# Will this change to a Trainium2 kernel pass its check?

The kernel runs 4 model parts in a row (deberta, fastc, griffin, zamba) on the 8 cores of one Trainium2 chip. It is written with Tile and Bass and kept as a source tree under src/, which a build step joins into one file. The check builds it, runs it in the instruction-level simulator with the race detector on, and compares the outputs with a reference. The source before the change passes.

## The change

~~~diff
--- /dev/null
+++ b/src/common/spread.py
@@ -0,0 +1,11 @@
+from src.common.window import ROWS
+def rows(g, table, pieces, outs, picked, spread_a, spread_d):
+    nc = g.nc
+    for lane, cols, bank, at in pieces:
+        out = g.arena.bank(bank)[0:ROWS, at : at + cols.stop - cols.start]
+        nc.tensor.matmul(out, lhsT=g.c.pick[:, lane, 0:ROWS], rhs=table[:, cols], start=True, stop=True).then_inc(picked, 1)
+    for engine, src, out, count in outs:
+        on, copy, sem = (nc.scalar, nc.scalar.copy, spread_a) if engine == "act" else (nc.vector, nc.vector.tensor_copy, spread_d)
+        on.wait_ge(picked, count)
+        copy(out, src).then_inc(sem, 1)
+
--- a/src/common/stream.py
+++ b/src/common/stream.py
@@ -25,8 +25,12 @@
         load(g, n, g.loads[n], calm)
 def free(g, n, reader):
     reader.then_inc(g.ring.freed[n % TURNS], 1)
-def sent(g, source):
-    g.nc.sync.clobber_nop([g.nc.sync.lower_ap(source)])
+def sent(g, us):
+    sp, issued = g.nc.sync, g.sem.pool[3]
+    with g.tc.tile_critical(name="sent", done={(issued, 1): []}):
+        g.nc.gpsimd.nop().then_inc(issued, 1)
+        sp.wait_ge(issued, 1)
+        sp.nop(cycle_cnt=int(us * 1200))
 def arrived(g, first):
     first.then_inc(g.ring.calm, 1)
 def load(g, n, pieces, calm):
--- a/src/deberta/load.py
+++ b/src/deberta/load.py
@@ -1,9 +1,9 @@
 import concourse.bass as bass
 from src.common import stream, window
 from src.common.arena import BF16, P, WEIGHTS, recut
-from src.common.window import ROWS
+from src.common.consts import LANES
 from src.deberta.config import E, FC, KC
-from src.deberta.plan import B_A, B_DOWN, B_O, B_UP, G_A, W_DOWN, W_O, W_QKV, W_UP
+from src.deberta.plan import B_A, B_DOWN, B_O, B_UP, G_A, W_DOWN, W_O, W_QKV, W_UP, WIDE
 RAW = 3 * E * KC
 def first(g):
     d, act = g.deberta, g.nc.scalar
@@ -32,14 +32,9 @@
         nc.gpsimd.memset(t, 0.0)
     items = [(d.far_b[:], hankel(g, d.far_b, 1, 384 - 384 * odd)), g.c.core()]
     items += [(d.xr[at : at + n, :], w("x")[bass.ds(first, n), :]) for first, n, at in window.pieces(g.c.pid)]
-    items += [(d.flat[lane : lane + 1, :], w(n)[:].unsqueeze(0)) for n, lane in (("b_o", B_O), ("b_down", B_DOWN))]
+    items += [(d.flat[LANES[i] : LANES[i] + 1, :], w(n)[:].unsqueeze(0)) for n, i in {"b_o": B_O, "b_down": B_DOWN, **WIDE}.items()]
     stream.bring(g, "de_small", g.sem.small[7], nc.sync, items)
     stream.feed(g, W_O, W_UP + 2)
-def late(g):
-    d = g.deberta
-    stream.sent(g, d.mixt[:])
-    items = [(d.wide[0:ROWS, i, :], g.ins["deberta_" + n][:].unsqueeze(0).partition_broadcast(ROWS)) for i, n in enumerate(("g_a", "b_a", "g_m", "b_m"))]
-    stream.bring(g, "de_wide", g.sem.small[4], g.nc.sync, items)
 def hankel(g, out, row, first):
     far = g.ins["deberta_pos_bias"]
     view = far[row : row + 1, bass.ds(first, P)] if isinstance(row, int) else far[bass.ds(row, 1), bass.ds(first, P)]
--- a/src/deberta/mix.py
+++ b/src/deberta/mix.py
@@ -1,16 +1,20 @@
-from src.common import clock, norms, stream
+from src.common import clock, norms, spread, stream
 from src.common.window import ROWS
 from src.deberta.config import D, EPS, KC
-from src.deberta.plan import B_A, B_O, G_A, W_O
+from src.deberta.plan import B_A, B_O, G_A, W_O, WIDE
 LEFT, RIGHT = slice(0, 512), slice(512, 768)
 def sums(g):
     return g.arena.bank(0)[0:ROWS, :], g.arena.bank(1)[0:ROWS, 0:256]
 def run(g):
     nc, d, arena = g.nc, g.deberta, g.arena
-    summed, s = g.sem.pe[0], g.sem.norm
+    summed, picked, s = *g.sem.pe[:2], g.sem.norm
+    spread_a, spread_d = g.sem.act[0], g.sem.dve[0]
     left, right = sums(g)
     done = {
         (summed, 2): [d.mixr[:], d.w_o[:], d.flat[:], d.xr[:], g.c.pick[:]],
+        (picked, 8): [],
+        (spread_a, 3): [d.wide[:], *arena.held(2, 4)],
+        (spread_d, 3): [d.wide[:], *arena.held(3, 5, 7)],
         (s.tallied, 4): [d.bn[:]],
         (s.rooted, 1): [g.c.root[:]],
         (s.shifted, 1): [d.mv[:]],
@@ -21,19 +25,33 @@
         (s.fed_a, 2): [d.x1t[:], *arena.held(5)],
     }
     with g.tc.tile_critical(name="de_mix", done=done):
-        add_up(g, (left, right), summed)
+        add_up(g, (left, right), summed, picked, spread_a, spread_d)
         norms.moments(g, 0, ((left, (summed, 1)), (right, (summed, 2))), d.bn, d.mv, EPS)
         norms.centre(g, 0, (("dve", left, d.cen[:, LEFT]), ("act", right, d.cen[:, RIGHT])), d.mv)
         clock.keep(g, 6, 7)
         parts = ((range(0, 4), 4, (s.centred_d, 1), "dve"), (range(4, 6), 5, (s.centred_a, 1), "act"))
         norms.flip(g, 0, d.cen[:], parts, d.x1t, d.cols[:, G_A : G_A + KC], d.cols[:, B_A : B_A + KC])
-def add_up(g, outs, summed):
+def wide(g, picked, spread_a, spread_d):
+    d, arena = g.deberta, g.arena
+    n = [WIDE[v] for v in ("g_a", "b_a", "g_m", "b_m")]
+    pieces = [(n[0], LEFT, 2, 0), (n[1], LEFT, 3, 0), (n[2], LEFT, 4, 0), (n[3], LEFT, 5, 0)]
+    pieces += [(n[i], RIGHT, 2 + 5 * (i // 2), i % 2 * 256) for i in range(4)]
+    bank = lambda b: arena.bank(b)[0:ROWS, :]
+    both = lambda b: bank(b).rearrange("t (i f) -> t i f", i=2)
+    out = lambda i: d.wide[0:ROWS, i, LEFT]
+    spread.rows(g, d.flat, pieces[:4], [("act", bank(2), out(0), 1), ("dve", bank(3), out(1), 2), ("act", bank(4), out(2), 3), ("dve", bank(5), out(3), 4)], picked, spread_a, spread_d)
+    g.nc.tensor.wait_ge(spread_a, 1)
+    spread.rows(g, d.flat, pieces[4:], [("act", both(2), d.wide[0:ROWS, 0:2, RIGHT], 6), ("dve", both(7), d.wide[0:ROWS, 2:4, RIGHT], 8)], picked, spread_a, spread_d)
+def add_up(g, outs, summed, picked, spread_a, spread_d):
     pe, d = g.nc.tensor, g.deberta
     for out, cols in zip(outs, (LEFT, RIGHT)):
         pe.matmul(out, lhsT=g.c.eye[0:ROWS, 0:ROWS], rhs=d.xr[:, cols], start=True, stop=False)
     bias = lambda out, cols: pe.matmul(out, lhsT=g.c.pick[:, B_O, 0:ROWS], rhs=d.flat[:, cols], start=False, stop=cols is RIGHT)
     bias(outs[0], LEFT)
-    clock.keep(g, 6, 24)
+    wide(g, picked, spread_a, spread_d)
+    clock.keep(g, 6, 16)
+    pe.wait_ge(spread_a, 3)
+    pe.wait_ge(spread_d, 3)
     for out, cols in zip(outs, (LEFT, RIGHT)):
         for r in range(8):
             last = pe.matmul(out, lhsT=d.mixr[:, r, :], rhs=d.w_o[:, r * D + cols.start : r * D + cols.stop], start=False, stop=cols is LEFT and r == 7)
--- a/src/deberta/plan.py
+++ b/src/deberta/plan.py
@@ -3,6 +3,7 @@
 from src.common.window import LEFT, RIGHT, ROWS
 from src.deberta.config import D, E, FC, KC, T
 B_O, B_DOWN = 0, 1
+WIDE = {"g_a": 2, "b_a": 3, "g_m": 4, "b_m": 5}
 B_Q, B_K, B_V, G_A, B_A, B_UP = 0, 1, 2, 3, 9, 15
 COLS = 39
 W_QKV, W_O, W_UP, W_DOWN = 0, 1, 2, 5
--- a/src/fastc/load.py
+++ b/src/fastc/load.py
@@ -3,8 +3,8 @@
 from src.common.arena import P
 from src.common.consts import LANES
 from src.common.window import OWN, ROWS
-from src.fastc.config import KC, REACH, TAPS
-from src.fastc.plan import COLS, FLAT, NCOLS, TAP
+from src.fastc.config import D, KC, REACH, TAPS
+from src.fastc.plan import COLS, FLAT, NCOLS, TAP, WIDE
 def run(g):
     f = g.fastc
     g.nc.gpsimd.memset(f.flat[:], 0.0)
@@ -16,8 +16,8 @@
         items += [(f.turn[at : at + n, i, :], w(name)[bass.ds(first, n), :]) for i, name in enumerate(("cos", "sin"))]
     stream.bring(g, "fc_small", g.sem.small[8], g.nc.sync, items)
 def late(g):
-    f = g.fastc
-    items = [(f.wide[0:ROWS, i, :], g.ins["fastc_" + n][:].unsqueeze(0).partition_broadcast(ROWS)) for i, n in enumerate(("g_out", "b_out"))]
+    flat = g.deberta.flat
+    items = [(flat[LANES[i] : LANES[i] + 1, 0:D], g.ins["fastc_" + n][:].unsqueeze(0)) for n, i in WIDE.items()]
     stream.bring(g, "fc_wide", g.sem.small[1], g.nc.sync, items)
 def prepare(g):
     nc, f = g.nc, g.fastc
--- a/src/fastc/plan.py
+++ b/src/fastc/plan.py
@@ -7,6 +7,7 @@
 COLS |= {"b_f1up": TAP + TAPS * KC, "b_f2up": TAP + TAPS * KC + FC, "b_pw1": TAP + TAPS * KC + 2 * FC}
 NCOLS = COLS["b_pw1"] + 2 * KC
 FLAT = {n: i for i, n in enumerate(("b_f1down", "b_q", "b_k", "b_v", "b_f2down", "b_o", "b_pw2"))}
+WIDE = {"g_out": 2, "b_out": 3}
 F1_UP, F1_DOWN, W_QKV, W_MID, W_PW2, F2_UP, F2_DOWN = 8, 10, 12, 13, 14, 15, 17
 CONSTS = {
     "rows": (0, [P, P], BF16),
--- a/src/fastc/project.py
+++ b/src/fastc/project.py
@@ -1,10 +1,10 @@
 from concourse import mybir
-from src.common import stream
+from src.common import spread, stream
 from src.common.arena import BF16
 from src.common.window import MINE, ROWS
 from src.fastc.config import D, EPS2, KC, STREAM
 from src.fastc.half import fed, norm, norm_done
-from src.fastc.plan import FLAT, W_PW2, W_QKV
+from src.fastc.plan import FLAT, W_PW2, W_QKV, WIDE
 ALU = mybir.AluOpType
 Q, K, V = range(3)
 def keys(g):
@@ -35,6 +35,7 @@
     made, turned = g.sem.pe[:2]
     filed = g.sem.act[0]
     spun, doubled = g.sem.dve[:2]
+    picked, spread_a = g.sem.pe[2], g.sem.act[1]
     w, w_pw2 = stream.slot(g, W_QKV), stream.slot(g, W_PW2)
     done = {
         (doubled, 1): [w_pw2[:]],
@@ -42,6 +43,8 @@
         (spun, 4): [f.by[:], f.turn[:], *arena.held(2)],
         (turned, 1): [f.qk[:], g.c.eye[:]],
         (filed, 2): [f.qz[:], *arena.held(5)],
+        (picked, 2): [g.deberta.flat[:]],
+        (spread_a, 2): [f.wide[:], *arena.held(0, 4)],
     }
     with g.tc.tile_critical(name="fc_queries", done=done):
         make(g, Q, 2, made, None)
@@ -51,6 +54,9 @@
         for i in range(2):
             lanes = slice(i * 64, i * 64 + 64)
             nc.scalar.copy(f.qz[lanes, i::2, :], out[lanes]).then_inc(filed, 1)
+        pieces = [(i, slice(0, D), bank, 0) for i, bank in zip(WIDE.values(), (0, 4))]
+        outs = [("act", arena.bank(bank)[0:ROWS, :], f.wide[0:ROWS, i, :], i + 1) for i, bank in enumerate((0, 4))]
+        spread.rows(g, g.deberta.flat, pieces, outs, picked, spread_a, None)
         nc.vector.tensor_scalar(w_pw2[:, 0 : KC * D], w_pw2[:, 0 : KC * D], 2.0, None, ALU.mult).then_inc(doubled, 1)
 def make(g, n, bank, made, waits):
     pe, f, w = g.nc.tensor, g.fastc, stream.slot(g, W_QKV)
--- a/src/schedule.py
+++ b/src/schedule.py
@@ -42,11 +42,11 @@
     with Exchange(g.tc, de_sends.heads_outs(g)) as x:
         de_attend.run(g)
         de_sends.heads(g, x)
+    stream.sent(g, 1.0)
     g.c.picks()
     fc_load.clear(g)
     gr_load.clear(g)
     tables.fetch(g, ACT.Gelu_apprx_tanh)
-    de_load.late(g)
     de_mix.run(g)
     stream.feed(g, 5, 11)
     fc_load.prepare(g)
@@ -57,6 +57,7 @@
 def fastc(g):
     fc_half.run(g, 1)
     tables.fetch(g, ACT.Exp)
+    fc_load.late(g)
     za_load.run(g)
     with Exchange(g.tc, fc_sends.keys_outs(g) + de_sends.rows_outs(g)) as x:
         fc_project.keys(g)
@@ -64,9 +65,7 @@
         de_sends.rows(g, x, 2)
     fc_project.queries(g)
     fc_attend.run(g)
-    stream.feed(g, 15, 18, 2)
-    fc_load.late(g)
-    stream.feed(g, 19, 22, 2)
+    stream.feed(g, 15, 22, 2)
     tables.fetch(g, ACT.Sigmoid)
     fc_conv.run(g)
     stream.feed(g, 23, 24)
~~~

## Review

The change replaces broadcast loads by matmuls from flat rows and rewrites stream.sent as a critical section. What is the order of the stages in src/schedule.py, before and after the points where the change moves the late loads and sent?

~~~text
$ cat -n src/schedule.py | sed -n '1,80p'
1	from concourse import mybir
2	from src.common import stream, tables
3	from src.common.arena import BF16, WORK
4	from src.common.consts import Consts
5	from src.common.exchange import Exchange
6	from src.common.window import OWN
7	from src.deberta import attend as de_attend, ffn as de_ffn, load as de_load, mix as de_mix, plan as de_plan, project as de_project, sends as de_sends
8	from src.fastc import attend as fc_attend, close as fc_close, conv as fc_conv, half as fc_half, load as fc_load, plan as fc_plan, project as fc_project, sends as fc_sends
9	from src.griffin import enter as gr_enter, load as gr_load, mlp as gr_mlp, plan as gr_plan, recur as gr_recur, rows as gr_rows, sends as gr_sends
10	from src.zamba import close as za_close, enter as za_enter, load as za_load, mix as za_mix, plan as za_plan, sends as za_sends
11	ACT = mybir.ActivationFunctionType
12	def place(g):
13	    g.loads = de_plan.loads(g.ins) | fc_plan.loads(g.ins) | gr_plan.loads(g.ins)
14	    shift = lambda plan, by: {n: (at + by, *rest) for n, (at, *rest) in plan.items()}
15	    fc_at = max(de_plan.END, za_plan.END)
16	    gr_at = fc_at + fc_plan.END
17	    work = gr_at + gr_plan.END
18	    lay = lambda name, consts, at, plan: g.arena.lay(name, shift(consts, at) | shift(plan, work), WORK)
19	    g.deberta = lay("de", de_plan.CONSTS, 0, de_plan.WORK)
20	    g.fastc = lay("fc", fc_plan.CONSTS, fc_at, fc_plan.WORK)
21	    g.griffin = lay("gr", gr_plan.CONSTS, gr_at, gr_plan.WORK)
22	    g.zamba = lay("za", za_plan.CONSTS, 0, za_plan.WORK)
23	    dram = lambda name, shape: g.nc.dram_tensor(name, shape, BF16)
24	    g.y_all = [dram("y0_all", [8, OWN, 768]), dram("y1_all", [8, OWN, 512]), dram("y2_all", [512, 8, 128])]
25	def run(g):
26	    place(g)
27	    g.c = Consts(g.nc, g.arena)
28	    g.c.index()
29	    de_load.first(g)
30	    g.c.made()
31	    g.loads |= za_plan.loads(g.ins, g.c.pid)
32	    de_load.slots(g)
33	    de_load.run(g)
34	    deberta(g)
35	    fastc(g)
36	    griffin(g)
37	    zamba(g)
38	def deberta(g):
39	    de_project.run(g)
40	    g.c.turned()
41	    fc_load.run(g)
42	    with Exchange(g.tc, de_sends.heads_outs(g)) as x:
43	        de_attend.run(g)
44	        de_sends.heads(g, x)
45	    g.c.picks()
46	    fc_load.clear(g)
47	    gr_load.clear(g)
48	    tables.fetch(g, ACT.Gelu_apprx_tanh)
49	    de_load.late(g)
50	    de_mix.run(g)
51	    stream.feed(g, 5, 11)
52	    fc_load.prepare(g)
53	    de_ffn.run(g)
54	    stream.feed(g, 12, 14)
55	    gr_load.run(g)
56	    tables.fetch(g, ACT.Silu)
57	def fastc(g):
58	    fc_half.run(g, 1)
59	    tables.fetch(g, ACT.Exp)
60	    za_load.run(g)
61	    with Exchange(g.tc, fc_sends.keys_outs(g) + de_sends.rows_outs(g)) as x:
62	        fc_project.keys(g)
63	        fc_sends.keys(g, x)
64	        de_sends.rows(g, x, 2)
65	    fc_project.queries(g)
66	    fc_attend.run(g)
67	    stream.feed(g, 15, 18, 2)
68	    fc_load.late(g)
69	    stream.feed(g, 19, 22, 2)
70	    tables.fetch(g, ACT.Sigmoid)
71	    fc_conv.run(g)
72	    stream.feed(g, 23, 24)
73	    fc_half.run(g, 2)
74	    stream.feed(g, 25, 27)
75	def griffin(g):
76	    gr_load.prepare(g)
77	    tables.fetch(g, ACT.Gelu_apprx_tanh)
78	    with Exchange(g.tc, gr_sends.u_outs(g) + fc_sends.rows_outs(g)) as x:
79	        fc_close.run(g)
80	        gr_enter.scale(g)
~~~

The schedule gives the order at lines 38-74, and lines 15-22 lay the deberta and zamba constants both from offset 0 and all the WORK plans from one common offset. Where do deberta flat and wide lie, and are they in CONSTS or WORK?

~~~text
$ cat -n src/deberta/plan.py | sed -n '1,75p'
1	from src.common.arena import BF16, F32, P
2	from src.common.stream import cols, rows
3	from src.common.window import LEFT, RIGHT, ROWS
4	from src.deberta.config import D, E, FC, KC, T
5	B_O, B_DOWN = 0, 1
6	B_Q, B_K, B_V, G_A, B_A, B_UP = 0, 1, 2, 3, 9, 15
7	COLS = 39
8	W_QKV, W_O, W_UP, W_DOWN = 0, 1, 2, 5
9	CONSTS = {
10	    "rows": (0, [40, P], BF16),
11	    "cols": (256, [P, 40], F32),
12	    "far_a": (416, [P, 1408], BF16),
13	    "far_b": (3232, [P, 1024], BF16),
14	    "flat": (5280, [P, D], BF16),
15	    "wide": (6816, [P, 4, D], BF16),
16	    "xr": (12960, [ROWS, D], BF16),
17	}
18	END = 14496
19	WORK = {
20	    "x0": (0, [P, 2, D], BF16),
21	    "x1": (3072, [P, 2, D], BF16),
22	    "x2": (6144, [P, 2, D], BF16),
23	    "pt": (0, [P, 2, 6, 384], BF16),
24	    "xt": (9216, [P, KC, T], BF16),
25	    "hid": (9216, [P, FC, ROWS], BF16),
26	    "hi": (14400, [ROWS, D], BF16),
27	    "lo": (15936, [ROWS, D], BF16),
28	    "w": (18432, [P, 3, KC, P], BF16),
29	    "res": (18432, [ROWS, D], F32),
30	    "qt": (23040, [P, T], BF16),
31	    "qb": (24576, [P, 384], BF16),
32	    "cen": (23040, [ROWS, D], BF16),
33	    "ka": (25344, [P, T], BF16),
34	    "x1t": (25344, [P, KC, ROWS], BF16),
35	    "v": (26880, [P, 6, P], BF16),
36	    "y": (26880, [ROWS, D], BF16),
37	    "p": (37088, [P, 3, T], BF16),
38	    "diag": (31488, [P, 2, P], BF16),
39	    "stat": (32000, [P, 9, 4], F32),
40	    "mixt": (32160, [P, LEFT + T + RIGHT], BF16),
41	    "mixr": (33728, [P, 8, ROWS], BF16),
42	    "bn": (35456, [ROWS, 2, 6], F32),
43	    "mv": (35520, [ROWS, 4], F32),
44	    "kb": (35552, [P, T], BF16),
45	}
46	def loads(ins):
47	    w = lambda n: ins["deberta_w_" + n]
48	    out = {}
49	    heads = w("o")[:, :].rearrange("(i h e) n -> e i h n", i=4, h=3)
50	    out[W_O] = [(j * D, heads[:, :, h, :], lane, 2 * D) for j in range(2) for h, lane in ((2 * j, 0), (1, E))]
51	    for i in range(3):
52	        out[W_UP + i] = [(0, cols(w("up"), 1024 * i, 1024))]
53	        out[W_DOWN + i] = [(0, rows(w("down"), 8 * i, 8 * i + 8))]
54	    return out
~~~

Schedule line 22 lays the zamba constants from offset 0, the same as deberta. Which zamba tiles could share bytes with deberta flat?

~~~text
$ cat -n src/zamba/plan.py | sed -n '1,80p'
1	import concourse.bass as bass
2	from src.common.arena import BF16, F32, P
3	from src.common.stream import rows
4	from src.zamba.config import BLOCKS, COLS, HEADS, K, T, TAPS, V
5	G_A, G_O, TAP = 0, 16, 20
6	U_COLS = 1024
7	NCOLS = TAP + TAPS * BLOCKS
8	W_Z, W_U, W_O = 28, 30, 32
9	CONSTS = {
10	    "rows": (0, [64, P], BF16),
11	    "cols": (256, [P, NCOLS], F32),
12	    "skip": (448, [P, HEADS], BF16),
13	    "head": (480, [HEADS, 2], BF16),
14	    "rate": (512, [HEADS, 2], F32),
15	    "raw_dt": (544, [P, 2 * K, HEADS], BF16),
16	    "w_dt": (672, [P, K, HEADS], BF16),
17	    "tri": (736, [P, P], F32),
18	    "ones": (1248, [P, P], F32),
19	    "sel": (1760, [HEADS, HEADS, P], F32),
20	    "one": (3808, [HEADS, T], F32),
21	    "taps": (4832, [P, BLOCKS, TAPS, P], BF16),
22	}
23	END = 10976
24	WORK = {
25	    "scale": (0, [P, T], F32),
26	    "sq": (1024, [P, T], F32),
27	    "sums": (2048, [P, 2], F32),
28	    "all_sums": (2080, [P, 8, 2], F32),
29	    "root": (2144, [P, 2], F32),
30	    "diag": (2176, [P, 2, P], F32),
31	    "dt": (3200, [HEADS, 2, T], F32),
32	    "step": (5248, [HEADS, T], F32),
33	    "by": (6272, [P, 2, 2, HEADS], F32),
34	    "link": (6336, [P, T + 128], F32),
35	    "fade": (7872, [P, HEADS, T + 128], F32),
36	    "w": (14016, [P, 2, T + 128], BF16),
37	    "v": (15552, [P, HEADS, 2, P], BF16),
38	    "m": (18944, [P, 2, T], F32),
39	    "sq2": (20992, [P, HEADS, T], BF16),
40	    "mg0": (23040, [P, T], BF16),
41	    "mg1": (23552, [P, T], BF16),
42	    "mg2": (24064, [P, T], BF16),
43	    "mg3": (24576, [P, T], BF16),
44	    "x": (25088, [P, 2, COLS], BF16),
45	    "y0": (26112, [P, COLS], BF16),
46	    "y1": (26624, [P, COLS], BF16),
47	    "sums2": (27136, [P, 2], F32),
48	    "all_sums2": (27168, [P, 8, 2], F32),
49	    "root2": (27232, [P, 2], F32),
50	    "h": (29184, [P, 8, T], BF16),
51	    "all_y0": (29184, [P, 8, COLS], BF16),
52	    "all_y1": (33280, [P, 8, COLS], BF16),
53	    "raw": (33280, [P, BLOCKS, 3 + T], BF16),
54	    "u": (36416, [P, BLOCKS, T], BF16),
55	    "gate": (39488, [P, HEADS, T], BF16),
56	    "out0": (43296, [P, 8, COLS], BF16),
57	    "out1": (47392, [P, 8, COLS], BF16),
58	    "outs0": (51488, [P, 8, COLS], BF16),
59	    "outs1": (55584, [P, 8, COLS], BF16),
60	}
61	def loads(ins, pid):
62	    w = lambda n: ins["zamba_w_" + n]
63	    out = {}
64	    for h in range(2):
65	        out[W_Z + h] = [(i * 4 * 512, rows(w("z"), i * K + 4 * h, i * K + 4 * h + 4)) for i in range(2)]
66	        out[W_U + h] = []
67	        for i in range(2):
68	            part = rows(w("u"), i * K + 4 * h, i * K + 4 * h + 4)
69	            first = i * 4 * U_COLS
70	            out[W_U + h] += [(first, part[:, :, bass.ds(pid * 512, 512)], 0, U_COLS), (first + 512, part[:, :, V:], 0, U_COLS)]
71	        out[W_O + h] = [(0, rows(w("o"), 2 * h, 2 * h + 2))]
72	    return out
~~~

Deberta flat takes bytes 5280 to 6816 of CONSTS, inside zamba taps from 4832. The change reads pick with lanes 0 to 5 and stores rows at partitions LANES[i]. What are LANES and pick, and how many lanes do they hold?

~~~text
$ cat -n src/common/consts.py | sed -n '1,80p'
1	import concourse.bass as bass
2	import numpy as np
3	from src.common.arena import BF16, CONSTS, F32, P
4	from src.common.window import LEFT, OWN, POSITIONS, ROWS
5	EDGE = 0
6	TABLE = ROWS
7	LANES = (0, 1, 2, 3, 4, 32, 33)
8	def core_table():
9	    t = np.zeros((8, TABLE), np.float32)
10	    for c in range(8):
11	        for i in range(ROWS):
12	            t[c, EDGE + i] = 0 <= OWN * c - LEFT + i < POSITIONS
13	    return t
14	class Consts:
15	    def __init__(self, nc, arena):
16	        self.nc = nc
17	        put = lambda name, shape, dtype=BF16: arena.place(CONSTS, name, shape, dtype)
18	        flip = np.eye(P, dtype=np.float32)
19	        eye, self.flipped = nc.inline_tensor(flip, name="eye_c"), nc.inline_tensor(flip[::-1].copy(), name="anti_c")
20	        self.eye32, self.anti32 = put("eye32", [P, P], F32), put("anti32", [P, P], F32)
21	        nc.scalar.dma_start(out=self.eye32[:], in_=eye[:, :])
22	        self.eye, self.anti, self.eye2 = (put(name, [P, P]) for name in ("eye", "anti", "eye2"))
23	        self.ones = put("ones", [P, 512])
24	        nc.gpsimd.memset(self.ones[:], 1.0)
25	        self.pick = put("pick", [P, len(LANES), P])
26	        self.warm = put("warm", [1, 1], F32)
27	        self.twice = put("twice", [P, 1], F32)
28	        self.root = put("root", [P, 1], F32)
29	        self.table = put("table", [P, TABLE], F32)
30	    def index(self):
31	        nc = self.nc
32	        self.pid, self.pid_of = nc.sync.partition_id(), {nc.vector: nc.vector.partition_id(), nc.gpsimd: nc.gpsimd.partition_id()}
33	    def made(self):
34	        nc = self.nc
35	        nc.scalar.dma_start(out=self.anti32[:], in_=self.flipped[:, :])
36	        nc.vector.tensor_copy(self.eye[:], self.eye32[:])
37	        nc.gpsimd.memset(self.warm[:], 0.0)
38	        nc.gpsimd.memset(self.twice[:], 1.0)
39	        nc.gpsimd.memset(self.twice[32:64, :], 2.0)
40	        nc.gpsimd.memset(self.root[:], -0.5)
41	    def core(self):
42	        core = self.nc.inline_tensor(core_table(), name="core_c")
43	        return self.table[:], core[bass.ds(self.pid, 1), :].partition_broadcast(P)
44	    def turned(self):
45	        self.nc.gpsimd.tensor_copy(self.anti[:], self.anti32[:])
46	    def picks(self):
47	        dve = self.nc.vector
48	        for first, count in ((0, 5), (5, 2)):
49	            lane = LANES[first]
50	            rows = self.eye[:, lane : lane + count].unsqueeze(2).to_broadcast([P, count, P])
51	            dve.tensor_copy(self.pick[:, first : first + count, :], rows)
52	        dve.tensor_scalar_mul(self.eye2[:], self.eye[:], 2.0)
~~~

LANES is (0, 1, 2, 3, 4, 32, 33), so WIDE indices 2 to 5 mean partitions 2, 3, 4 and 32. The one hazard named so far is the overlap of flat and taps. The name sem.pool[3] is used by the new sent. How are the semaphores made and grouped, and who else uses index 3 of pool?

~~~text
$ grep -rnE 'alloc_semaphore|pool=|pool\[|pe=|dve=|keep\(g|clear_sem|sem_clear' src
src/griffin/recur.py:28:        clock.keep(g, 7, 4)
src/griffin/mlp.py:18:            clock.keep(g, 4, 28)
src/griffin/mlp.py:76:            clock.keep(g, 4, 6)
src/griffin/rows.py:15:    rooted = g.sem.pool[0]
src/griffin/rows.py:50:        clock.keep(g, 4, 8)
src/griffin/rows.py:70:    clock.keep(g, 4, 30)
src/griffin/enter.py:12:    turned, squared, shrunk, gained, rooted = g.sem.pe[0], g.sem.act[0], *g.sem.dve[:2], g.sem.pool[0]
src/griffin/enter.py:28:        clock.keep(g, 6, 22)
src/deberta/mix.py:27:        clock.keep(g, 6, 7)
src/deberta/mix.py:36:    clock.keep(g, 6, 24)
src/deberta/project.py:14:    packed = g.sem.pool[0]
src/deberta/project.py:31:        clock.keep(g, 0, 6)
src/deberta/ffn.py:39:        clock.keep(g, 4, 13)
src/deberta/attend.py:14:    scaled = g.sem.pool[0]
src/deberta/attend.py:45:                keep(g, s - 2, turned, mixed, kept, moved)
src/deberta/attend.py:85:def keep(g, n, turned, mixed, kept, moved):
src/common/clock.py:1:def keep(g, bank, count):
src/common/arena.py:16:    def place(self, region, name, shape, dtype=BF16):
src/common/arena.py:31:    def bank(self, i, dtype=F32):
src/common/stream.py:17:        landed=[tc.alloc_semaphore(f"landed{i}") for i in range(TURNS)],
src/common/stream.py:18:        freed=[tc.alloc_semaphore(f"freed{i}") for i in range(TURNS)],
src/common/stream.py:19:        calm=tc.alloc_semaphore("calm"),
src/common/consts.py:17:        put = lambda name, shape, dtype=BF16: arena.place(CONSTS, name, shape, dtype)
src/common/consts.py:18:        flip = np.eye(P, dtype=np.float32)
src/common/sems.py:7:            setattr(self, engine, [tc.alloc_semaphore(f"{engine}{i}") for i in range(count)])
src/common/sems.py:8:        self.small = [tc.alloc_semaphore(f"small{i}") for i in range(9)]
src/common/sems.py:9:        self.norm = SimpleNamespace(**{name: tc.alloc_semaphore(name) for name in NORM})
src/fastc/conv.py:34:        clock.keep(g, 6, 4)
src/fastc/conv.py:45:        clock.keep(g, 6, 7)
src/fastc/attend.py:10:    scaled = g.sem.pool[0]
src/fastc/attend.py:26:        clock.keep(g, 6, 22)
src/fastc/attend.py:37:                keep(g, s - 2, turned, mixed, kept, moved)
src/fastc/attend.py:56:def keep(g, h, turned, mixed, kept, moved):
src/fastc/half.py:12:    clock.keep(g, 6, warm)
src/zamba/mix.py:11:    gated = g.sem.pool[0]
src/zamba/mix.py:29:                last = clock.keep(g, 4, 2)
src/zamba/close.py:44:    added, rooted = g.sem.dve[0], g.sem.pool[0]
src/zamba/close.py:55:        clock.keep(g, 2 * q + 1, 5)
src/zamba/enter.py:32:    rooted = g.sem.pool[0]
src/zamba/enter.py:53:        clock.keep(g, 7, 3)
(41 lines in all)
~~~

Which pages and lines in docs treat tile_critical and its done map?

~~~text
$ grep -rnE 'tile_critical|done=' docs
(library or docs, not printed)
~~~

The sems grep named src/common/sems.py. How many semaphores does each engine list have?

~~~text
$ cat -n src/common/sems.py | sed -n '1,15p'
1	from types import SimpleNamespace
2	COUNTS = {"pe": 6, "act": 5, "dve": 7, "pool": 4}
3	NORM = {"tallied": "dve", "rooted": "pool", "shifted": "dve", "centred_d": "dve", "centred_a": "act", "flipped": "pe", "fed_d": "dve", "fed_a": "act"}
4	class Sems:
5	    def __init__(self, tc):
6	        for engine, count in COUNTS.items():
7	            setattr(self, engine, [tc.alloc_semaphore(f"{engine}{i}") for i in range(count)])
8	        self.small = [tc.alloc_semaphore(f"small{i}") for i in range(9)]
9	        self.norm = SimpleNamespace(**{name: tc.alloc_semaphore(name) for name in NORM})
~~~

Zamba taps share bytes with deberta flat, and schedule line 10 imports zamba's load. Which function writes taps?

~~~text
$ cat -n src/zamba/load.py | sed -n '1,70p'
1	import concourse.bass as bass
2	import numpy as np
3	from concourse import mybir
4	from src.common import stream, vectors
5	from src.common.arena import P
6	from src.common.stream import rows
7	from src.zamba.config import BLOCKS, GET, HEADS, K, PUT, TAPS, V
8	from src.zamba.plan import G_A, G_O, NCOLS, TAP, U_COLS, W_U, W_Z
9	ACT, ALU = mybir.ActivationFunctionType, mybir.AluOpType
10	def run(g):
11	    z, pid = g.zamba, g.c.pid
12	    w = lambda n: g.ins["zamba_" + n]
13	    items = [(z.rows[at : at + k, :], w(n)[:].rearrange("(k p) -> k p", p=P)) for at, n, k in ((G_A, "g_a", 2 * K), (G_O, "g_o", HEADS))]
14	    val = w("taps")[:, bass.ds(pid * 512, 512)].rearrange("j (b p) -> b j p", p=P)
15	    items += [(z.rows[TAP + 4 * b : TAP + 4 * b + TAPS, :], val[b]) for b in range(HEADS)]
16	    for e, b in enumerate((PUT, GET)):
17	        items += [(z.rows[TAP + 4 * b : TAP + 4 * b + TAPS, :], w("taps")[:, bass.ds(pid // 4 * P + (V + 256 * e), P)])]
18	    items += [(z.skip[:], w("skip")[:].unsqueeze(0).partition_broadcast(P))]
19	    items += [(z.head[:, i : i + 1], w(n)[:].unsqueeze(1)) for i, n in enumerate(("dt_bias", "a_log"))]
20	    items += [(z.tri[:], g.nc.inline_tensor(np.triu(np.ones((P, P), np.float32)), name="tri_c")[:, :])]
21	    items += [(z.raw_dt[:], rows(w("w_dt"), 0, 2 * K))]
22	    stream.bring(g, "za_small", g.sem.small[3], g.nc.sync, items)
23	def prepare(g):
24	    nc, z = g.nc, g.zamba
25	    dve, act = nc.vector, nc.scalar
26	    turned, raised = g.sem.pe[0], g.sem.act[0]
27	    listed, tapped, rated, joined = g.sem.dve[:4]
28	    cleared = g.sem.pool[0]
29	    done = {
30	        (turned, 1): [z.rows[:], g.c.eye[:]],
31	        (listed, 1): [z.cols[:], *g.arena.held(6)],
32	        (raised, 1): [],
33	        (tapped, BLOCKS * TAPS): [z.taps[:]],
34	        (rated, 3): [z.rate[:], z.head[:], z.sel[:], g.c.eye32[:]],
35	        (joined, 3): [z.raw_dt[:], z.w_dt[:], z.cols[:]],
36	        (cleared, 2): [z.ones[:], z.one[:]],
37	    }
38	    with g.tc.tile_critical(name="za_prepare", done=done):
39	        for t in (z.ones, z.one):
40	            nc.gpsimd.memset(t[:], 1.0).then_inc(cleared, 1)
41	        vectors.turn(g, z.rows, z.cols, NCOLS, 6, (turned, 1), listed)
42	        act.activation(z.rate[:, 1:2], z.head[:, 1:2], ACT.Exp).then_inc(raised, 1)
43	        dve.tensor_copy(z.rate[:, 0:1], z.head[:, 0:1]).then_inc(rated, 1)
44	        dve.tensor_copy(z.sel[:], g.c.eye32[0:HEADS, 0:HEADS].unsqueeze(2).to_broadcast([HEADS, HEADS, P])).then_inc(rated, 1)
45	        dve.wait_ge(raised, 1)
46	        dve.tensor_scalar(z.rate[:, 1:2], z.rate[:, 1:2], -1.0, None, ALU.mult).then_inc(rated, 1)
47	        dve.wait_ge(listed, 1)
48	        for b in range(BLOCKS):
49	            for j in range(TAPS):
50	                at = TAP + 4 * b + j
51	                dve.tensor_scalar(z.taps[:, b, j, :], g.c.eye[:], z.cols[:, at : at + 1], None, ALU.mult).then_inc(tapped, 1)
52	        for i in range(2):
53	            gain = z.cols[:, G_A + i * K : G_A + (i + 1) * K].unsqueeze(2).to_broadcast([P, K, HEADS])
54	            dve.tensor_tensor(z.raw_dt[:, i * K : (i + 1) * K, :], z.raw_dt[:, i * K : (i + 1) * K, :], gain, ALU.mult).then_inc(joined, 1)
55	        dve.wait_ge(joined, 2)
56	        dve.tensor_tensor(z.w_dt[:], z.raw_dt[:, 0:K, :], z.raw_dt[:, K:, :], ALU.add).then_inc(joined, 1)
57	def join(g, n):
58	    nc, z, w = g.nc, g.zamba, stream.slot(g, n)
59	    width, half = (512, n - W_Z) if n < W_U else (U_COLS, n - W_U)
60	    scaled_b = g.sem.act[0]
61	    scaled_a, joined = g.sem.dve[:2]
62	    done = {(scaled_a, 4): [], (scaled_b, 4): [], (joined, 4 if n < W_U else 6): [w[:], z.cols[:]]}
63	    with g.tc.tile_critical(name=f"za_join{n}", done=done):
64	        for k in range(4):
65	            part = lambda i: w[:, (i * 4 + k) * width : (i * 4 + k + 1) * width]
66	            gain = lambda i: z.cols[:, G_A + i * K + 4 * half + k : G_A + i * K + 4 * half + k + 1]
67	            nc.scalar.activation(part(1), part(1), ACT.Copy, scale=gain(1)).then_inc(scaled_b, 1)
68	            nc.vector.tensor_scalar(part(0), part(0), gain(0), None, ALU.mult).then_inc(scaled_a, 1)
69	            nc.vector.wait_ge(scaled_a, k + 1)
70	            nc.vector.wait_ge(scaled_b, k + 1)
~~~

The bank named STREAM is the accumulating one in fastc, and the change writes banks 0 and 4. What number is STREAM, and which banks do the fastc stages hold?

~~~text
$ grep -rnE 'STREAM|ROWS =|OWN =|LEFT =|^D\b|D, |held\(' src/fastc
src/fastc/config.py:1:T, D, HEADS, E, F = 768, 512, 8, 64, 2048
src/fastc/config.py:6:STREAM = 7
src/fastc/close.py:4:from src.fastc.config import D, EPS2, STREAM
src/fastc/close.py:9:    total = g.arena.bank(STREAM)[0:ROWS, :]
src/fastc/close.py:13:        (shaped, 2): [f.y[:], f.t[:], f.mv[:], f.wide[:], *g.arena.held(STREAM)],
src/fastc/project.py:5:from src.fastc.config import D, EPS2, KC, STREAM
src/fastc/project.py:15:    total = arena.bank(STREAM)[0:ROWS, :]
src/fastc/project.py:18:        (made, 2): [f.ht[:], w[:], f.flat[:], g.c.pick[:], *arena.held(STREAM)],
src/fastc/project.py:19:        (spun, 4): [f.by[:], f.turn[:], *arena.held(0)],
src/fastc/project.py:21:        (filed, 2): [f.own[:], f.v[:], *arena.held(0, 6)],
src/fastc/project.py:42:        (spun, 4): [f.by[:], f.turn[:], *arena.held(2)],
src/fastc/project.py:44:        (filed, 2): [f.qz[:], *arena.held(5)],
src/fastc/plan.py:4:from src.fastc.config import D, FC, HEADS, KC, REACH, T, TAPS
src/fastc/plan.py:10:F1_UP, F1_DOWN, W_QKV, W_MID, W_PW2, F2_UP, F2_DOWN = 8, 10, 12, 13, 14, 15, 17
src/fastc/plan.py:51:    out[W_QKV] = [(n * KC * D, rows(w(c), 0, KC)) for n, c in enumerate("qkv")]
src/fastc/plan.py:52:    out[W_MID] = [(0, rows(w("pw1"), 0, KC)), (KC * 2 * D, rows(w("o"), 0, KC))]
src/fastc/conv.py:6:from src.fastc.config import D, EPS, EPS2, KC, REACH, STREAM, TAPS
src/fastc/conv.py:8:from src.fastc.plan import COLS, FLAT, W_MID, W_PW2
src/fastc/conv.py:15:    total, swept_rows = arena.bank(STREAM)[0:ROWS, :], arena.bank(2)[0:ROWS, :]
src/fastc/conv.py:20:        (gated, KC + 1): [f.gate[:], f.cols[:], g.c.table[:], *arena.held(0)],
src/fastc/conv.py:24:        (s.centred_d, 4): [f.mv[:], *arena.held(2)],
src/fastc/conv.py:25:        (s.flipped, 4): [f.cen[:], g.c.eye[:], g.c.ones[:], *arena.held(6)],
src/fastc/conv.py:26:        (s.fed_a, 2 + KC): [f.u2[:], f.ht[:], *arena.held(4, 5)],
src/fastc/conv.py:27:        (summed, 1): [f.u2[:], f.flat[:], g.c.pick[:], w_pw2[:], *arena.held(STREAM)],
src/fastc/conv.py:41:                    stream.free(g, W_MID, last)
src/fastc/attend.py:3:from src.fastc.config import D, E, HEADS, KC, STREAM
src/fastc/attend.py:14:        (raised, HEADS): arena.held(0, 2),
src/fastc/attend.py:15:        (moved, HEADS): [*arena.held(4)],
src/fastc/attend.py:16:        (kept, HEADS): [*arena.held(5)],
src/fastc/attend.py:20:        (stored, 1): arena.held(6),
src/fastc/attend.py:21:        (summed, 1): [f.mixt[:], f.flat[:], g.c.pick[:], w[:], *arena.held(STREAM)],
src/fastc/attend.py:76:    total = g.arena.bank(STREAM)[0:ROWS, :]
src/fastc/load.py:27:        (listed, 1): [f.cols[:], *g.arena.held(6)],
src/fastc/half.py:4:from src.fastc.config import D, EPS, EPS2, FC, KC, STREAM
src/fastc/half.py:21:        (s.flipped, 2): [f.cen[:], g.c.eye[:], g.c.ones[:], *g.arena.held(6)],
src/fastc/half.py:22:        (s.fed_a, 2): [out[:], *g.arena.held(4)],
src/fastc/half.py:23:        (s.fed_d, 2): [out[:], f.cols[:], *g.arena.held(5)],
src/fastc/half.py:34:    total = arena.bank(STREAM)[0:ROWS, :]
src/fastc/half.py:39:        (lit, 4): [f.cols[:], *arena.held(0, 2)],
src/fastc/half.py:40:        (summed, 1): [*([g.deberta.y[:], g.c.eye2[:]] if n == 1 else []), f.hid[:], f.flat[:], g.c.pick[:], *arena.held(STREAM), *(w[:] for w in w_down)],
~~~

STREAM is 7, so banks 0 and 4 in the queries stage do not touch the running sum, and za_prepare writes the overlapping taps. The grep pointed to 02-tile.md lines 118 to 160. What does done demand of semaphores and tensors?

~~~text
$ cat -n docs/trainium-docs/programming-models/02-tile.md | sed -n '116,168p'
(library or docs, not printed)
~~~

The Tile page showed that, for a section with done=, values count from section entry, that a tile named by more than one key counts as done once each of those values has been reached, and that Tile takes two tensors which alloc_sbuf_tensor_at placed on shared bytes under different names for aliases and orders accesses to them where a section begins or ends and in code that is in no section, though not between the instructions of one body; the section totals 8, 3, 3 and 2, 2, 1 match the increments in the change. The deberta feed-forward stage reads wide and flat after the change. Which banks, semaphores and done entries does it hold?

~~~text
$ cat -n src/deberta/ffn.py | sed -n '1,65p'
1	from concourse import mybir
2	from src.common import clock, ffn, norms
3	from src.common.window import ROWS
4	from src.deberta.config import D, EPS, FC
5	from src.deberta.mix import LEFT, RIGHT, sums
6	from src.deberta.plan import B_DOWN, B_UP, W_DOWN, W_UP
7	ACT, ALU = mybir.ActivationFunctionType, mybir.AluOpType
8	def run(g):
9	    nc, d, arena = g.nc, g.deberta, g.arena
10	    pe, s = nc.tensor, g.sem.norm
11	    grouped, summed = g.sem.pe[:2]
12	    lit = g.sem.act[0]
13	    kept, shaped = g.sem.dve[:2]
14	    outs = sums(g)
15	    done = {
16	        (grouped, 2): [d.w_up[0][:]],
17	        (grouped, 4): [d.w_up[1][:]],
18	        (grouped, FC // 4): [d.x1t[:], d.w_up[2][:]],
19	        (lit, FC // 4): [d.cols[:], *arena.held(4, 5, 6, 7)],
20	        (summed, 1): [g.c.ones[:], d.hid[:], d.hi[:], d.lo[:], d.flat[:], g.c.pick[:], g.c.eye[:], *(w[:] for w in d.w_down)],
21	        (kept, 5): [],
22	        (s.tallied, 4): [d.bn[:]],
23	        (s.rooted, 1): [g.c.root[:]],
24	        (shaped, 4): [d.y[:], d.res[:], d.mv[:], d.wide[:], *arena.held(0)],
25	    }
26	    with g.tc.tile_critical(name="de_ffn", done=done):
27	        split(g, outs, kept)
28	        up = lambda k, f: d.w_up[f // 8][:, k * 1024 + f % 8 * 128 : k * 1024 + f % 8 * 128 + 128]
29	        ffn.rise(g, d.x1t, None, up, d.cols[:, B_UP : B_UP + FC], ACT.Gelu_apprx_tanh, d.hid, (4, 5, 6, 7), {8: W_UP, 16: W_UP + 1}, grouped, lit)
30	        pe.wait_ge(kept, 2)
31	        down = lambda f, j: d.w_down[f // 8][:, f % 8 * D + (LEFT, RIGHT)[j].start : f % 8 * D + (LEFT, RIGHT)[j].stop]
32	        ffn.fall(g, d.hid, outs, down, False, {0: W_UP + 2, 8: W_DOWN, 16: W_DOWN + 1, 23: W_DOWN + 2}, lit, True)
33	        pe.wait_ge(kept, 5)
34	        for out, cols in zip(outs, (LEFT, RIGHT)):
35	            for part in (d.hi, d.lo):
36	                pe.matmul(out, lhsT=g.c.eye[0:ROWS, 0:ROWS], rhs=part[:, cols], start=False, stop=False)
37	            last = pe.matmul(out, lhsT=g.c.pick[:, B_DOWN, 0:ROWS], rhs=d.flat[:, cols], start=False, stop=True)
38	        last.then_inc(summed, 1)
39	        clock.keep(g, 4, 13)
40	        norms.moments(g, 0, [(out, (summed, 1)) for out in outs], d.bn, d.mv, EPS)
41	        shape(g, outs, shaped)
42	def split(g, outs, kept):
43	    dve, d = g.nc.vector, g.deberta
44	    mean, root = (d.mv[:, i : i + 1] for i in (norms.MEAN, norms.ROOT))
45	    for out, cols in zip(outs, (LEFT, RIGHT)):
46	        dve.scalar_tensor_tensor(d.res[:, cols], out, mean, d.wide[0:ROWS, 0, cols], ALU.subtract, ALU.mult).then_inc(kept, 1)
47	    dve.wait_ge(kept, 2)
48	    dve.scalar_tensor_tensor(d.res[:], d.res[:], root, d.wide[0:ROWS, 1, :], ALU.mult, ALU.add).then_inc(kept, 1)
49	    dve.wait_ge(kept, 3)
50	    dve.tensor_copy(d.hi[:], d.res[:]).then_inc(kept, 1)
51	    dve.wait_ge(kept, 4)
52	    dve.tensor_tensor(d.lo[:], d.res[:], d.hi[:], ALU.subtract).then_inc(kept, 1)
53	def shape(g, outs, shaped):
54	    dve, d = g.nc.vector, g.deberta
55	    mean, root = (d.mv[:, i : i + 1] for i in (norms.MEAN, norms.ROOT))
56	    for out, cols in zip(outs, (LEFT, RIGHT)):
57	        dve.scalar_tensor_tensor(d.res[:, cols], out, mean, d.wide[0:ROWS, 2, cols], ALU.subtract, ALU.mult).then_inc(shaped, 1)
58	    dve.wait_ge(g.sem.norm.rooted, 1)
59	    for i, cols in enumerate((LEFT, RIGHT)):
60	        dve.wait_ge(shaped, 1 + i)
61	        dve.scalar_tensor_tensor(d.y[:, cols], d.res[:, cols], root, d.wide[0:ROWS, 3, cols], ALU.mult, ALU.add).then_inc(shaped, 1)
~~~

The deberta load stage fills flat and reads window pieces. What precedes the de_small bring, whose item list the change grows, and what initialises flat?

~~~text
$ cat -n src/deberta/load.py | sed -n '1,50p'
1	import concourse.bass as bass
2	from src.common import stream, window
3	from src.common.arena import BF16, P, WEIGHTS, recut
4	from src.common.window import ROWS
5	from src.deberta.config import E, FC, KC
6	from src.deberta.plan import B_A, B_DOWN, B_O, B_UP, G_A, W_DOWN, W_O, W_QKV, W_UP
7	RAW = 3 * E * KC
8	def first(g):
9	    d, act = g.deberta, g.nc.scalar
10	    d.w_qkv = [g.arena.put(f"raw_{c}", [P, RAW], BF16, WEIGHTS[0] + n * RAW * 2) for n, c in enumerate("qkv")]
11	    def x(i):
12	        view = g.ins["deberta_x"][i * 2 * P : (i + 1) * 2 * P, :].rearrange("(i p) f -> p i f", p=P)
13	        stream.bring(g, f"de_x{i}", g.sem.small[4 + i], act, [((d.x0, d.x1, d.x2)[i][:], view)])
14	    x(0)
15	    x(1)
16	    weights(g, 0, g.nc.sync)
17	    x(2)
18	    weights(g, 1, act)
19	def weights(g, n, queue):
20	    out, sem = g.deberta.w_qkv[n], (g.sem.small[2], g.sem.small[3], g.ring.landed[W_QKV])[n]
21	    stream.bring(g, f"de_w{n}", sem, queue, [(out[:], stream.rows_inner(g.ins["deberta_w_" + "qkv"[n]]))])
22	def run(g):
23	    nc, ins, d = g.nc, g.ins, g.deberta
24	    w = lambda n: ins["deberta_" + n]
25	    odd = g.c.pid % 2
26	    rows = [(d.rows[i : i + 1, at : at + E], w("b_" + n)[bass.ds(first, E)].unsqueeze(0)) for i, n in enumerate("qkv") for at, first in ((0, odd * P), (E, E))]
27	    rows += [(d.rows[at : at + k, :], w(n)[:].rearrange("(k p) -> k p", p=P)) for at, n, k in ((G_A, "g_a", KC), (B_A, "b_a", KC), (B_UP, "b_up", FC))]
28	    stream.bring(g, "de_rows", g.sem.small[0], nc.sync, rows)
29	    stream.bring(g, "de_far", g.sem.small[1], nc.sync, [(d.far_a[:], hankel(g, d.far_a, odd * 2, 0))])
30	    weights(g, 2, nc.sync)
31	    for t in (d.ka[E:P, :], d.kb[0:E, :], d.mixt[:], d.flat[:]):
32	        nc.gpsimd.memset(t, 0.0)
33	    items = [(d.far_b[:], hankel(g, d.far_b, 1, 384 - 384 * odd)), g.c.core()]
34	    items += [(d.xr[at : at + n, :], w("x")[bass.ds(first, n), :]) for first, n, at in window.pieces(g.c.pid)]
35	    items += [(d.flat[lane : lane + 1, :], w(n)[:].unsqueeze(0)) for n, lane in (("b_o", B_O), ("b_down", B_DOWN))]
36	    stream.bring(g, "de_small", g.sem.small[7], nc.sync, items)
37	    stream.feed(g, W_O, W_UP + 2)
38	def late(g):
39	    d = g.deberta
40	    stream.sent(g, d.mixt[:])
41	    items = [(d.wide[0:ROWS, i, :], g.ins["deberta_" + n][:].unsqueeze(0).partition_broadcast(ROWS)) for i, n in enumerate(("g_a", "b_a", "g_m", "b_m"))]
42	    stream.bring(g, "de_wide", g.sem.small[4], g.nc.sync, items)
43	def hankel(g, out, row, first):
44	    far = g.ins["deberta_pos_bias"]
45	    view = far[row : row + 1, bass.ds(first, P)] if isinstance(row, int) else far[bass.ds(row, 1), bass.ds(first, P)]
46	    return recut(view, [[1, P], [1, out.shape[1]]])
47	def slots(g):
48	    d = g.deberta
49	    d.w_o = stream.slot(g, W_O)
50	    d.w_up, d.w_down = ([stream.slot(g, n + i) for i in range(3)] for n in (W_UP, W_DOWN))
~~~

Line 31 of load.py zeroes flat before the de_small bring, and the Tile page puts later code that depends on a section's use of a listed tile behind that tile's done value. With no hazard shown to fire, does the check of the changed kernel agree?

## Verdict

1. The change replaces broadcast loads of the wide tiles by pick matmuls from deberta flat plus ACT and DVE copies, and replaces sent's clobber_nop on mixt by a GpSimd increment, an SP wait and an SP nop.
2. Lanes: WIDE 2 to 5 give partitions 2, 3, 4 and 32; consts.py lines 7 and 46-51 build these lanes in pick. load.py line 31 zeroes flat, so unused partitions add zero.
3. De_mix: PE rewrites bank 2 after spread_a 1 and waits for 3 and 3 before the w_o matmuls and the flips into banks 4 and 5. The totals 4+4, 2+1 and 2+1 match done; de_ffn's reads of wide wait for both keys.
4. Queries: banks 0 and 4 are not STREAM, which is 7. Totals 2 and 2 match, and the copies release both banks to fc_attend.
5. Flat: the late bring waits for de_ffn's summed, which lists flat. Zamba taps (from 4832) overlap flat (5280 to 6816); za_prepare writes them, and Tile orders aliases behind picked 2. This weighs most and comes out ordered.
6. Sent: sems.py line 2 gives pool four entries; its one increment meets the listed 1. That the scheduler closes no cycle around this section is likely, not proved by lines read. Other users of pool[3] are likely absent; the list that would show them was cut at 40 lines.

Forecast: passes.

## The check

~~~text
tile_stack_deberta_fastc_griffin_zamba.py: 48 modules, 2471 lines
Relative error of output 0 in the simulator: 3.128e-03
Relative error of output 1 in the simulator: 4.646e-03
Relative error of output 2 in the simulator: 7.251e-03
Relative error of output 3 in the simulator: 8.437e-03
1 passed
~~~

## What the pass rests on

The check passed with all four outputs within tolerance, which settled the verdict, though not why it is safe. The PE wait for spread_a 1 in mix.py is the line that separates the ACT copy of bank 2 from the second batch. Does the race detector report bank 2 once that wait is gone?

In wide of src/deberta/mix.py the first g_a piece fills bank 2 columns 0 to 512, and ACT copies it after picked 1. The second batch rewrites the same bank 2 columns with the RIGHT pieces of g_a and b_a. The PE wait for spread_a 1 orders this overwrite behind the ACT read. Tile adds no waits between the instructions of the section body, and the later PE wait for spread_a 3 comes behind the overwrite. Without the wait, PE and ACT access bank 2 unordered, so the race detector should stop the run.

~~~diff
--- a/src/deberta/mix.py
+++ b/src/deberta/mix.py
@@ -40,7 +40,6 @@
     both = lambda b: bank(b).rearrange("t (i f) -> t i f", i=2)
     out = lambda i: d.wide[0:ROWS, i, LEFT]
     spread.rows(g, d.flat, pieces[:4], [("act", bank(2), out(0), 1), ("dve", bank(3), out(1), 2), ("act", bank(4), out(2), 3), ("dve", bank(5), out(3), 4)], picked, spread_a, spread_d)
-    g.nc.tensor.wait_ge(spread_a, 1)
     spread.rows(g, d.flat, pieces[4:], [("act", both(2), d.wide[0:ROWS, 0:2, RIGHT], 6), ("dve", both(7), d.wide[0:ROWS, 2:4, RIGHT], 8)], picked, spread_a, spread_d)
 def add_up(g, outs, summed, picked, spread_a, spread_d):
     pe, d = g.nc.tensor, g.deberta
~~~

The kernel should build, and the simulator should raise a RaceCondition in de_mix between the ACT copy that reads PSUM pair1 (bank 2) and a second-batch PE matmul from src/common/spread.py that writes it.

~~~text
tile_stack_deberta_fastc_griffin_zamba.py: 48 modules, 2470 lines
E   concourse.bass_interp.WorkerRaceCondition: Worker process crashed during simulation: 1 (exit code 1), 2 (exit code 1), 3 (exit code 1), 4 (exit code 1), 5 (exit code 1), 6 (exit code 1), 7 (exit code 1), 8 (exit code 1)
E   Worker 1 raised bass_rust.PsumBankConflict: PSUM bank conflict (core 0): PE WRITE(pair1) and the earlier Activation READ(pair1) both use PSUM bank 2, partitions 0-31, and nothing orders them: the earlier instruction is Activation instruction #35 and engine PE is only synchronized with Activation instructions through #33. Two engines may not access one 2048-byte PSUM bank within the same 32-partition quadrant at the same time, reads included and whether or not their bytes overlap (here partitions 0-107 on Activation and 0-107 on PE): the bank is one single-ported RAM per partition and the hardware does not arbitrate. On trn2 the NEFF runs to completion and NRT reports TRAINIUM_NC_ERROR_TYPE_PSUM_COLLISION (NRT_EXEC_COMPLETED_WITH_ERR, code 1004), a colliding read can return corrupted data and a colliding Activation or DVE write is mostly dropped; measured for every pairing of a PE write, an Activation read or write and a DVE read or write in one block, clean across quadrants and across banks. Order the two with a semaphore wait, or put them on different banks. (neuron-cc's schedul
E   Prior Instruction I-987 : ACT TensorCopy wait:S[act0]>=12 out=[dt.bfloat16@timed_kernel/de_wide_135_set:[[3072, 108], [1, 512]]] in=[dt.float32@pair1_set:[[1024, 108], [1, 512]]]  update:S[act0]++1 layer=timed_kernel
E   Current Instruction I-994 :  PE Matmult out=[dt.float32@pair1_set:[[1024, 108], [1, 256]]] in=[dt.bfloat16@timed_kernel/de_flat_134_set+512:[[768, 128], [1, 256]], dt.bfloat16@timed_kernel/pick_297_set+256:[[896, 128], [1, 108]]] start_tensor_calc=True stop_tensor_calc=True tile_size=(128, 128) tile_position=(0, 0)  update:S[pe1]++1 layer=timed_kernel
E   Prior READ AP: PhysicalAccessPattern(ap=[[1024, 108], [1, 512]], offset=0, dtype=dt.float32, dynamic_ap_info=None, memref='pair1', memsetref='pair1_set', shape_register=None, bass_ap=None)
E   Current WRITE AP: PhysicalAccessPattern(ap=[[1024, 108], [1, 256]], offset=0, dtype=dt.float32, dynamic_ap_info=None, memref='pair1', memsetref='pair1_set', shape_register=None, bass_ap=None)
E   Prior Instruction Traceback:
E     File "test_sim_stack_deberta_fastc_griffin_zamba.py", line 1161, in test_tile_stack_deberta_fastc_griffin_zamba
E       _rtest()
E     File "test_sim_stack_deberta_fastc_griffin_zamba.py", line 867, in test_tile_stack_deberta_fastc_griffin_zamba
E       _ret = tile_stack_deberta_fastc_griffin_zamba_kernel(tc, ins, outs)
E     File "src/main.py:26, in tile_stack_deberta_fastc_griffin_zamba_kernel
E       schedule__run(g)
E     File "src/schedule.py:34, in schedule__run
E       schedule__deberta(g)
E     File "src/schedule.py:50, in schedule__deberta
E       deberta_mix__run(g)
E     File "src/deberta/mix.py:28, in deberta_mix__run
E       deberta_mix__add_up(g, (left, right), summed, picked, spread_a, spread_d)
E     File "src/deberta/mix.py:50, in deberta_mix__add_up
E       deberta_mix__wide(g, picked, spread_a, spread_d)
E     File "src/deberta/mix.py:42, in deberta_mix__wide
E       common_spread__rows(g, d.flat, pieces[:4], [("act", bank(2), out(0), 1), ("dve", bank(3), out(1), 2), ("act", bank(4), out(2), 3), ("dve", bank(5), out(3), 4)], picked, spread_a, spread_d)
E     File "src/common/spread.py:10, in common_spread__rows
E       copy(out, src).then_inc(sem, 1)
E   Current Instruction Traceback:
E     File "test_sim_stack_deberta_fastc_griffin_zamba.py", line 1161, in test_tile_stack_deberta_fastc_griffin_zamba
E       _rtest()
E     File "test_sim_stack_deberta_fastc_griffin_zamba.py", line 867, in test_tile_stack_deberta_fastc_griffin_zamba
E       _ret = tile_stack_deberta_fastc_griffin_zamba_kernel(tc, ins, outs)
E     File "src/main.py:26, in tile_stack_deberta_fastc_griffin_zamba_kernel
E       schedule__run(g)
E     File "src/schedule.py:34, in schedule__run
E       schedule__deberta(g)
E     File "src/schedule.py:50, in schedule__deberta
E       deberta_mix__run(g)
E     File "src/deberta/mix.py:28, in deberta_mix__run
E       deberta_mix__add_up(g, (left, right), summed, picked, spread_a, spread_d)
E     File "src/deberta/mix.py:50, in deberta_mix__add_up
E       deberta_mix__wide(g, picked, spread_a, spread_d)
...
E       common_spread__rows(g, d.flat, pieces[4:], [("act", both(2), d.wide[0:common_window__ROWS, 0:2, deberta_mix__RIGHT], 6), ("dve", both(7), d.wide[0:common_window__ROWS, 2:4, deberta_mix__RIGHT], 8)], picked, spread_a, spread_d)
E     File "src/common/spread.py:6, in common_spread__rows
E       nc.tensor.matmul(out, lhsT=g.c.pick[:, lane, 0:common_window__ROWS], rhs=table[:, cols], start=True, stop=True).then_inc(picked, 1)
E   (The other workers' errors are in this exception's `raised`, and on stderr.)
1 failed
~~~

## Why

In wide of src/deberta/mix.py, ACT copies g_a's left part out of PSUM bank 2 and increments spread_a, and PE waits for spread_a 1 before the second batch of pick matmuls rewrites that bank. With the wait the changed kernel passed. With only that wait removed, worker 1 raised PsumBankConflict: nothing ordered the PE write of pair1, bank 2, behind the earlier ACT read. The runs do not isolate the other parts, such as the flat rows, the copies in fc_queries or the new sent.

To carry away: in these runs, a PE rewrite of a PSUM bank that ACT reads earlier in the same section held while PE waited for the increment of ACT's copy, and failed once that wait was gone and nothing else ordered the two.

Read before the verdict: src/schedule.py:1-80, src/deberta/plan.py:1-75, src/zamba/plan.py:1-80, src/common/consts.py:1-80, src/common/sems.py:1-15, src/zamba/load.py:1-70, docs/trainium-docs/programming-models/02-tile.md:116-168, src/deberta/ffn.py:1-65, src/deberta/load.py:1-50.
